# Will this change to a Trainium2 kernel pass its check?

The kernel runs 3 model parts in a row (unet, rnnt, qwen05) on the 8 cores of one Trainium2 chip. It is written with Tile and Bass and kept as a source tree under src/, which a build step joins into one file. The check builds it, runs it in the instruction-level simulator with the race detector on, and compares the outputs with a reference. The source before the change passes.

## The change

~~~diff
--- a/src/qwen05/layer.py
+++ b/src/qwen05/layer.py
@@ -25,14 +25,12 @@
         heads.run(k, p, b, norm.Beside(k, p, a, 2 * i + 1))
         k.table("Silu")
         up.run(k, p, a, w, FIRST)
-        during(i, "first")
         mixed.run(k, b, w, norm.Beside(k, p, b, 2 * i + 1))
         up.run(k, p, a, w, LAST)
-        during(i, "second")
         for t in range(2):
             down.run(k, a, w, t)
         up.run(k, p, b, w, FIRST)
-        during(i, "third")
+        during(i, "up")
         fold.run(k, p, a, 2 if i == 0 else None)
         if i:
             finish.run(k, a)
--- a/src/qwen05/norm.py
+++ b/src/qwen05/norm.py
@@ -15,15 +15,15 @@
         self.act, self.dve, self.pool = [], [h.x, h.norm, p.gains], [h.norm, k.c.neg_half]
     def behind(self, s, squared):
         s.dve.wait(s.act, squared)
-        for step in (1, 2):
+        for step in (0, 1):
             self.step(s, step)
     def step(self, s, step):
         v, h, n = self.k.nc.vector, self.h, self.h.norm
-        if step == 1:
+        if step == 0:
             s.dve.wait(s.dve, s.dve.up(v.tensor_scalar(out=n[:, 2:3], in0=n[:, 0:1], scalar1=1.0 / cf.C, scalar2=cf.EPS, op0=ALU.mult, op1=ALU.add)))
             s.pool.wait(s.dve, s.dve.up(v.tensor_scalar(out=n[:, 3:4], in0=n[:, 1:2], scalar1=1.0 / cf.C, scalar2=n[:, 2:3], op0=ALU.mult, op1=ALU.add)))
             self.rooted = roots.inverse(self.k, s, n[:, 4:5], n[:, 3:4])
-        elif step == 2:
+        elif step == 1:
             s.dve.wait(s.pool, self.rooted)
             done = s.dve.up(v.scalar_tensor_tensor(out=h.h[:], in0=h.x[:], scalar=n[:, 4:5], in1=self.p.gains[:, self.gain, :], op0=ALU.mult, op1=ALU.mult))
             s.finished(s.dve, done, h.h)
@@ -44,7 +44,7 @@
         if sums:
             at = cf.ROWS * h.g
             s.dve.wait(s.dve, s.dve.up(k.nc.vector.tensor_copy(h.norm[:, 0:2], sums[at : at + cf.ROWS, :])))
-        for step in (1, 2):
+        for step in (0, 1):
             alone.step(s, step)
     send(k, h)
 
--- a/src/schedule.py
+++ b/src/schedule.py
@@ -28,13 +28,9 @@
     def in_qwen(i, stage):
         if i == 0 and stage == "columns":
             rnnt_layer.send(k, r)
-        elif i == 0 and stage == "first":
-            send(qwen_load.attention(k, w[1], 1))
+        elif i == 0 and stage == "up":
             k.store(1, r.slots, range(4))
-        elif i == 0 and stage == "second":
-            send(qwen_load.mlp(k, w[1], 1)[:1])
-        elif i == 0 and stage == "third":
-            send(qwen_load.mlp(k, w[1], 1)[1:])
+            send(qwen_load.attention(k, w[1], 1) + qwen_load.mlp(k, w[1], 1))
     with tc.manual_schedule(), k.x.open(u.shared + r.shared + q.shared, MOVES):
         send(unet_load.first(k, u))
         k.table("Silu")
~~~

## Review

The diff moves the sends of qwen_load.attention and qwen_load.mlp for layer 1 from the points named "first", "second" and "third" to one point named "up" in src/schedule.py, which stands in src/qwen05/layer.py where "third" stood, and renumbers the norm steps. What do send, k.store and in_qwen touch in src/schedule.py, and in which order?

~~~text
$ cat -n src/schedule.py | sed -n '1,75p'
1	from src.common.kernel import Kernel
2	from src.qwen05 import layer as qwen_layer
3	from src.qwen05 import load as qwen_load
4	from src.qwen05 import plan as qwen_plan
5	from src.qwen05 import tables as qwen_tables
6	from src.rnnt import layer as rnnt_layer
7	from src.rnnt import load as rnnt_load
8	from src.rnnt import plan as rnnt_plan
9	from src.unet import layer as unet_layer
10	from src.unet import load as unet_load
11	from src.unet import plan as unet_plan
12	MOVES = 49
13	def run(tc, ins, outs):
14	    k = Kernel(tc, ins, outs)
15	    u, r, q = unet_plan.Plan(k), rnnt_plan.Plan(k), qwen_plan.Plan(k)
16	    w = [qwen_plan.Weights(k, i) for i in range(2)]
17	    send = k.stream.send
18	    def in_unet(stage):
19	        if stage == "conv1":
20	            send(unet_load.second(k, u))
21	            qwen_tables.fixed(k, q)
22	        elif stage == "conv2":
23	            send(unet_load.third(k, u) + qwen_load.vectors(k, q))
24	        elif stage == "heads":
25	            qwen_tables.loaded(k, q)
26	        elif stage == "project":
27	            send(rnnt_load.first(k, r) + rnnt_load.second(k, r))
28	    def in_qwen(i, stage):
29	        if i == 0 and stage == "columns":
30	            rnnt_layer.send(k, r)
31	        elif i == 0 and stage == "first":
32	            send(qwen_load.attention(k, w[1], 1))
33	            k.store(1, r.slots, range(4))
34	        elif i == 0 and stage == "second":
35	            send(qwen_load.mlp(k, w[1], 1)[:1])
36	        elif i == 0 and stage == "third":
37	            send(qwen_load.mlp(k, w[1], 1)[1:])
38	    with tc.manual_schedule(), k.x.open(u.shared + r.shared + q.shared, MOVES):
39	        send(unet_load.first(k, u))
40	        k.table("Silu")
41	        unet_layer.run(k, u, in_unet)
42	        send(rnnt_load.third(k, r))
43	        k.table("Sigmoid")
44	        rnnt_layer.steps(k, r, u.y, u.yrows)
45	        k.table("Exp")
46	        send(qwen_load.attention(k, w[0], 0))
47	        k.store(0, u.slots, range(6))
48	        rnnt_layer.mlp(k, r, q.halves, lambda: send(qwen_load.mlp(k, w[0], 0)))
49	        qwen_layer.run(k, q, w, r.sums, in_qwen)
50	        for h in q.halves:
51	            k.store(2, h.slots, h.tiles)
~~~

Those lines showed that send is k.stream.send, that w[1] is sent in three parts before the change, that k.store(1, r.slots) moves too, and that rnnt_layer.send runs at "columns". The hunk in src/qwen05/layer.py holds the during calls. In which order do heads, up, mixed, down and fold stand around them?

~~~text
$ cat -n src/qwen05/layer.py | sed -n '1,50p'
1	from src.qwen05 import columns
2	from src.qwen05 import down
3	from src.qwen05 import finish
4	from src.qwen05 import fold
5	from src.qwen05 import heads
6	from src.qwen05 import mixed
7	from src.qwen05 import norm
8	from src.qwen05 import project
9	from src.qwen05 import up
10	FIRST, LAST = slice(0, 3), slice(3, 5)
11	def run(k, p, weights, sums, during):
12	    a, b = p.halves
13	    for h in (a, b):
14	        norm.run(k, p, h, 0, sums)
15	    for i, w in enumerate(weights):
16	        if i == 0:
17	            columns.run(k, a)
18	            during(i, "columns")
19	        project.run(k, p, a, w, turned=True)
20	        if i:
21	            fold.run(k, p, b, 2 * i)
22	        heads.run(k, p, a)
23	        project.run(k, p, b, w)
24	        mixed.run(k, a, w)
25	        heads.run(k, p, b, norm.Beside(k, p, a, 2 * i + 1))
26	        k.table("Silu")
27	        up.run(k, p, a, w, FIRST)
28	        during(i, "first")
29	        mixed.run(k, b, w, norm.Beside(k, p, b, 2 * i + 1))
30	        up.run(k, p, a, w, LAST)
31	        during(i, "second")
32	        for t in range(2):
33	            down.run(k, a, w, t)
34	        up.run(k, p, b, w, FIRST)
35	        during(i, "third")
36	        fold.run(k, p, a, 2 if i == 0 else None)
37	        if i:
38	            finish.run(k, a)
39	        up.run(k, p, b, w, LAST)
40	        k.table("Exp")
41	        down.run(k, b, w, 0)
42	        if i == 0:
43	            columns.run(k, a)
44	        down.run(k, b, w, 1)
45	    fold.run(k, p, b)
46	    finish.run(k, b)
~~~

The diff calls send, which src/schedule.py line 17 binds to k.stream.send, and it moves k.store, with k built by Kernel at line 14. Where in src are the stream class, its send, the store function and the arena behind them defined?

~~~text
$ grep -rnE 'def send|def store|class |k\.stream|self\.stream|\.stream\.' src
src/qwen05/norm.py:12:class Beside:
src/qwen05/norm.py:30:class Nothing:
src/qwen05/norm.py:38:def send(k, h):
src/qwen05/plan.py:3:class Weights:
src/qwen05/plan.py:11:class Half:
src/qwen05/plan.py:32:class Plan:
src/qwen05/up.py:23:                    k.stream.open(nc.tensor.matmul(ps[0:n, 0, 0 : cf.HALF], lhsT=wt[:, 0, lo : lo + n], rhs=h.ht[:, 0, :], start=True, stop=False))
src/schedule.py:17:    send = k.stream.send
src/common/arena.py:29:class Arena:
src/common/arena.py:39:class Region:
src/common/stream.py:3:class Load(NamedTuple):
src/common/stream.py:9:class Stream:
src/common/stream.py:17:    def send(self, groups):
src/common/order.py:2:class Line:
src/common/order.py:14:class Lines:
src/common/consts.py:4:class Consts:
src/common/exchange.py:4:class Exchange:
src/common/exchange.py:16:    def send(self, dst, src, sem, pattern):
src/common/attend.py:7:class Item(NamedTuple):
src/common/kernel.py:7:class Kernel:
src/common/kernel.py:13:        self.stream, self.pid = stream.Stream(self), self.nc.sync.partition_id()
src/common/kernel.py:19:    def store(self, out, slots, blocks):
src/rnnt/down.py:22:def send(k, p):
src/rnnt/lstm.py:22:        k.stream.open(preload(k, p, 0))
src/rnnt/layer.py:20:def send(k, p):
src/rnnt/plan.py:4:class Plan:
src/rnnt/up.py:11:        k.stream.open(turn.blocks(k, banks(3), tiles[:1], n))
src/unet/project.py:28:                        k.stream.open(mm)
src/unet/plan.py:3:class Plan:
src/unet/leave.py:21:def send(k, p):
src/unet/conv.py:13:                    k.stream.open(mm)
src/unet/norms.py:13:def send(k, p, n):
src/build.py:43:class Module:
src/build.py:112:            self.edit(n.lineno, line.index(n.name.encode(), line.index(b"class " if isinstance(n, ast.ClassDef) else b"def ", n.col_offset) + 4), n.name, self.prefix + n.name)
~~~

The grep placed Stream and send in src/common/stream.py lines 9 and 17, and showed k.stream.open in src/qwen05/up.py line 23; layer.py showed mixed, up, down twice and up between "first" and the new point. How do send and open order a load against earlier readers, and does a merged send change a count?

~~~text
$ cat -n src/common/stream.py | sed -n '1,60p'
1	from typing import NamedTuple
2	RING = 4
3	class Load(NamedTuple):
4	    tensor: object
5	    out: object
6	    source: object
7	def whole(tensor, source):
8	    return Load(tensor, tensor[:], source)
9	class Stream:
10	    def __init__(self, k):
11	        self.tc, self.queue = k.tc, k.nc.sync
12	        self.ring = [k.tc.alloc_semaphore(f"load{i}") for i in range(RING)]
13	        self.gate, self.opened, self.turn = k.tc.alloc_semaphore("gate"), 0, 0
14	    def open(self, inst):
15	        inst.then_inc(self.gate, 1)
16	        self.opened += 1
17	    def send(self, groups):
18	        done, counts = {}, {}
19	        with self.tc.tile_critical(done=done):
20	            if self.opened:
21	                self.queue.wait_ge(self.gate, self.opened)
22	            for group in groups:
23	                sem = self.ring[self.turn % RING]
24	                self.turn += 1
25	                if counts.get(sem):
26	                    self.queue.wait_ge(sem, counts[sem])
27	                for load in group:
28	                    self.queue.dma_start(out=load.out, in_=load.source).then_inc(sem, 16)
29	                counts[sem] = counts.get(sem, 0) + 16 * len(group)
30	                done[(sem, counts[sem])] = [t[:] for t in {load.tensor.name: load.tensor for load in group}.values()]
~~~

Lines 14-30 showed that send waits for gate at opened, rotates four semaphores, and counts each from zero within one send; turn runs on from send to send, so merging leaves each group on its semaphore, while the wait of lines 25-26 then spans all the merged groups. Possible hazards: ring wait or reset inside one send, overwritten weights, late gate. Line 23 of src/qwen05/up.py raises gate. Which matmul raises it, and for which half and slice?

~~~text
$ cat -n src/qwen05/up.py | sed -n '1,50p'
1	from concourse import mybir
2	from src.common import matmul
3	from src.common import order
4	from src.qwen05 import columns
5	from src.qwen05 import config as cf
6	ACTF = mybir.ActivationFunctionType
7	def run(k, p, h, w, tiles):
8	    nc, hts = k.nc, cf.HT[tiles]
9	    pairs = [k.arena.pairs[(tiles.start + m) % 4] for m in range(len(hts))]
10	    first = tiles.start == 0
11	    pe, both = [w.gate, w.up, h.ht, *pairs], [*pairs, *p.sg]
12	    if first:
13	        pe += [*h.hrows, k.c.ident, *columns.pairs(k)]
14	        both += [h.ht, *columns.pairs(k)]
15	    with order.section(k, pe=pe, act=both, dve=[*both, h.hid]) as s:
16	        if first:
17	            columns.emit(k, s, h)
18	        pe, act, dve = s.pe.n, s.act.n, s.dve.n
19	        for m, (lo, n) in enumerate(hts):
20	            ps, sg, at = pairs[m], p.sg[m % 2], tiles.start + m
21	            for b, wt in enumerate((w.gate, w.up)):
22	                if m == b == 0:
23	                    k.stream.open(nc.tensor.matmul(ps[0:n, 0, 0 : cf.HALF], lhsT=wt[:, 0, lo : lo + n], rhs=h.ht[:, 0, :], start=True, stop=False))
24	                terms = ((wt[:, t, lo : lo + n], h.ht[:, t, :]) for t in range(int(m == b == 0), cf.KT))
25	                s.pe.up(matmul.accumulate(k, ps[0:n, b, 0 : cf.HALF], terms, start=not m == b == 0))
26	            if m >= 2:
27	                s.act.wait(s.dve, dve + m - 1)
28	            s.act.wait(s.pe, pe + 2 * m + 1)
29	            s.act.up(nc.scalar.activation(out=sg[0:n, :], in_=ps[0:n, 0, 0 : cf.HALF], func=ACTF.Silu))
30	            s.dve.wait(s.pe, pe + 2 * m + 2)
31	            s.dve.wait(s.act, act + m + 1)
32	            s.dve.up(nc.vector.tensor_mul(h.hid[0:n, at, :], sg[0:n, :], ps[0:n, 1, 0 : cf.HALF]))
~~~

Lines 21-23 showed that the first gate-weight matmul of every up section raises gate, so the last raise that the moved send waits for comes from that one matmul in the FIRST slice of half b. Weights, named in the hunk's w[1], is defined in src/qwen05/plan.py line 3. Where do the tiles of w[1] lie?

~~~text
$ cat -n src/qwen05/plan.py | sed -n '1,60p'
1	from src.common.arena import BF16, F32
2	from src.qwen05 import config as cf
3	class Weights:
4	    def __init__(self, k, i):
5	        put = k.arena.region(f"qwen weights {i}")
6	        self.layer = i
7	        self.q, self.k, self.v = (put(f"q{i}_w{n}", [128, 7, 128], BF16) for n in "qkv")
8	        self.o = put(f"q{i}_wo", [128, 7, cf.C], BF16)
9	        self.gate, self.up = put(f"q{i}_wg", [128, 7, cf.HID], BF16), put(f"q{i}_wu", [128, 7, cf.HID], BF16)
10	        self.down = put(f"q{i}_wd", [128, 5, cf.C], BF16)
11	class Half:
12	    def __init__(self, put, first, shared, slots, g):
13	        self.g, self.tiles = g, (2 * g, 2 * g + 1)
14	        name = lambda n: f"q{'ab'[g]}_{n}"
15	        self.x, self.h = put(name("x"), [cf.ROWS, cf.C], F32), put(name("h"), [cf.ROWS, cf.C], BF16)
16	        self.sq, self.norm = put(name("sq"), [cf.ROWS, cf.C], BF16), put(name("norm"), [cf.ROWS, 8], F32)
17	        self.hrows = [first(name(f"hrows{t}"), [128, cf.C], BF16) for t in range(2)]
18	        self.ht = put(name("ht"), [128, 7, cf.HALF], BF16)
19	        self.raw = [put(name(f"raw{i}"), [128, cf.HALF], BF16) for i in range(2)]
20	        self.t1 = [put(name(f"t1{i}"), [128, cf.HALF], BF16) for i in range(2)]
21	        self.t2 = [put(name(f"t2{i}"), [128, cf.HALF], BF16) for i in range(2)]
22	        self.q, self.k = put(name("q"), [128, cf.HALF], BF16), put(name("k"), [128, cf.HALF], BF16)
23	        self.v = put(name("v"), [128, 2, 128], BF16)
24	        self.soft = put(name("soft"), [128, 4, 4], F32)
25	        self.mix = [put(name(f"mix{t}"), [128, 128], BF16) for t in range(2)]
26	        self.mixes, self.mixt = shared(name("mixes"), [cf.ROWS, 8, 128], BF16), put(name("mixt"), [128, 7, cf.ROWS], BF16)
27	        self.hid = put(name("hid"), [128, 5, cf.HALF], BF16)
28	        self.part = [put(name(f"part{t}"), [128, cf.C], BF16) for t in range(2)]
29	        self.parts = [shared(name(f"parts{t}"), [128, cf.C], BF16) for t in range(2)]
30	        self.slots = slots(name("slots"), [cf.ROWS, 8, cf.C], BF16)
31	        self.shared = [*self.hrows, self.mixes, *self.parts, self.slots]
32	class Plan:
33	    def __init__(self, k):
34	        put = k.arena.region("tables")
35	        self.mask, self.perm = put("q_mask", [128, 128], BF16), put("q_perm", [128, 128], BF16)
36	        self.same, self.fold = put("q_same", [128, 16], F32), put("q_fold", [128, 2, cf.ROWS], BF16)
37	        self.cos, self.sin = put("q_cos", [128, cf.T], BF16), put("q_sin", [128, cf.T], BF16)
38	        self.gains = put("q_gains", [cf.ROWS, 4, cf.C], BF16)
39	        self.bv = put("q_bv", [128, 2, 128], BF16)
40	        self.rows, self.cols = put("q_rows", [4, 128], BF16), put("q_cols", [128, 4], F32)
41	        put = k.arena.region("angles")
42	        self.angles = [put(f"q_angle{i}", [128, 4, 32], BF16) for i in range(2)]
43	        self.angles4 = [put(f"q_angle4{i}", [128, 4, 4, 32], BF16) for i in range(2)]
44	        places = [k.arena.region(f"qwen half {g}") for g in range(2)]
45	        put = places[1]
46	        self.p = [put(f"q_p{i}", [128, 512], BF16) for i in range(2)]
47	        self.pt = [put(f"q_pt{i}", [128, 512], BF16) for i in range(2)]
48	        self.sg = [put(f"q_sg{i}", [128, cf.HALF], F32) for i in range(2)]
49	        others = [k.arena.region(f"qwen {name}") for name in ("first", "shared", "slots")]
50	        self.halves = [Half(place, *others, g) for g, place in enumerate(places)]
51	        self.shared = [t for h in self.halves for t in h.shared]
~~~

Lines 3-10 showed that each Weights uses the region named "qwen weights" plus its index from k.arena.region, with Arena in src/common/arena.py line 29. The hazard of overlap is still open. Where does that region lie, and who shares its bytes?

~~~text
$ cat -n src/common/arena.py | sed -n '1,75p'
1	from concourse import mybir
2	F32, BF16 = mybir.dt.float32, mybir.dt.bfloat16
3	BYTES = {F32: 4, BF16: 2}
4	BANK = 512
5	KB = 1024
6	SIZE = 207 * KB + 512
7	REGIONS = {
8	    "consts": (0, 1.75),
9	    "tables": (1.75, 12.5),
10	    "unet weights": (12.5, 27.5),
11	    "rnnt rows": (12.5, 15.25),
12	    "qwen first": (15.25, 22.5),
13	    "rnnt weights": (27.5, 109),
14	    "unet gathers": (54, 62),
15	    "unet convs": (62, 68.5),
16	    "qwen weights 1": (27.5, 70.5),
17	    "qwen half 0": (70.75, 97.75),
18	    "qwen shared": (97.75, 109),
19	    "qwen half 1": (109, 141.5),
20	    "unet work": (109, 145.5),
21	    "rnnt work": (109, 141.5),
22	    "rnnt vectors": (145.5, 151.5),
23	    "rnnt slots": (141.5, 151.75),
24	    "unet slots": (151.75, 161.75),
25	    "qwen weights 0": (162, 205),
26	    "angles": (205, 207.5),
27	    "qwen slots": (162, 190),
28	}
29	class Arena:
30	    def __init__(self, tc):
31	        self.nc = tc.nc
32	        self.slab = self.nc.alloc_sbuf_tensor("arena", [128, SIZE], mybir.dt.uint8)
33	        self.base = self.nc.sbuf_base - SIZE
34	        self.pairs = [self.nc.alloc_psum_tensor(f"banks{i}", [128, 2, BANK], F32) for i in range(4)]
35	    def banks(self, n):
36	        return self.pairs[n // 2][:, n % 2, :]
37	    def region(self, name):
38	        return Region(self, *(int(kb * KB) for kb in REGIONS[name]))
39	class Region:
40	    def __init__(self, arena, at, end):
41	        self.arena, self.at, self.end = arena, at, end
42	    def __call__(self, name, shape, dtype):
43	        size = BYTES[dtype]
44	        for n in shape[1:]:
45	            size *= n
46	        at, self.at = self.at, self.at + -(-size // 32) * 32
47	        assert at % 32 == 0 and self.at <= self.end, (name, self.at / KB, self.end / KB)
48	        return self.arena.nc.alloc_sbuf_tensor_at(name, list(shape), dtype, offset=self.arena.base + at)
~~~

Lines 7-28 place qwen weights 1 at 27.5-70.5 KB, inside rnnt weights and across unet gathers and unet convs, while qwen weights 0 lies at 162-205 KB and shares bytes only with qwen slots among those entries; release ordering was not shown. The src/qwen05/norm.py hunks renumber steps. Who calls step, and what does Beside guard?

~~~text
$ cat -n src/qwen05/norm.py | sed -n '1,60p'
1	from concourse import mybir
2	from src.common import order
3	from src.common import roots
4	from src.qwen05 import config as cf
5	ALU, ACTF = mybir.AluOpType, mybir.ActivationFunctionType
6	def squares(k, s, h, ready):
7	    for b in range(2):
8	        cols = slice(b * cf.WIDE, (b + 1) * cf.WIDE)
9	        s.act.wait(s.dve, ready[b])
10	        n = s.act.up(k.nc.scalar.activation(out=h.sq[:, cols], in_=h.x[:, cols], func=ACTF.Square, accum_out=h.norm[:, b : b + 1]))
11	    return n
12	class Beside:
13	    def __init__(self, k, p, h, gain):
14	        self.k, self.p, self.h, self.gain = k, p, h, gain
15	        self.act, self.dve, self.pool = [], [h.x, h.norm, p.gains], [h.norm, k.c.neg_half]
16	    def behind(self, s, squared):
17	        s.dve.wait(s.act, squared)
18	        for step in (1, 2):
19	            self.step(s, step)
20	    def step(self, s, step):
21	        v, h, n = self.k.nc.vector, self.h, self.h.norm
22	        if step == 1:
23	            s.dve.wait(s.dve, s.dve.up(v.tensor_scalar(out=n[:, 2:3], in0=n[:, 0:1], scalar1=1.0 / cf.C, scalar2=cf.EPS, op0=ALU.mult, op1=ALU.add)))
24	            s.pool.wait(s.dve, s.dve.up(v.tensor_scalar(out=n[:, 3:4], in0=n[:, 1:2], scalar1=1.0 / cf.C, scalar2=n[:, 2:3], op0=ALU.mult, op1=ALU.add)))
25	            self.rooted = roots.inverse(self.k, s, n[:, 4:5], n[:, 3:4])
26	        elif step == 2:
27	            s.dve.wait(s.pool, self.rooted)
28	            done = s.dve.up(v.scalar_tensor_tensor(out=h.h[:], in0=h.x[:], scalar=n[:, 4:5], in1=self.p.gains[:, self.gain, :], op0=ALU.mult, op1=ALU.mult))
29	            s.finished(s.dve, done, h.h)
30	class Nothing:
31	    dve = pool = ()
32	    def step(self, s, step):
33	        pass
34	    behind = step
35	def section(k, other, pe, act, dve):
36	    pool = {"pool": other.pool} if other.pool else {}
37	    return order.section(k, pe=pe, act=act, dve=[*dve, *other.dve], **pool)
38	def send(k, h):
39	    for i, out in enumerate(h.hrows):
40	        k.x.gather(out[:], h.h[16 * i : 16 * i + 16, :], "R s c -> S (R s) c")
41	def run(k, p, h, gain, sums=None):
42	    alone = Beside(k, p, h, gain)
43	    with order.section(k, dve=alone.dve + ([sums] if sums else []), pool=alone.pool) as s:
44	        if sums:
45	            at = cf.ROWS * h.g
46	            s.dve.wait(s.dve, s.dve.up(k.nc.vector.tensor_copy(h.norm[:, 0:2], sums[at : at + cf.ROWS, :])))
47	        for step in (1, 2):
48	            alone.step(s, step)
49	    send(k, h)
~~~

Lines 12-49 showed that step 1 starts the reciprocal root, step 2 waits for it and writes h.h, and that the sections list h.x, h.norm and gains; other callers were not in those lines. Which calls in src pass a step or behind?

~~~text
$ grep -rnE '\.step\(|\.behind\(|Beside|for step|range\(.*\bstep|qwen_load|def (attention|mlp|first|second|third)|"gate"|down\b.*whole|whole\(' src
src/qwen05/norm.py:12:class Beside:
src/qwen05/norm.py:18:        for step in (1, 2):
src/qwen05/norm.py:19:            self.step(s, step)
src/qwen05/norm.py:42:    alone = Beside(k, p, h, gain)
src/qwen05/norm.py:47:        for step in (1, 2):
src/qwen05/norm.py:48:            alone.step(s, step)
src/qwen05/layer.py:25:        heads.run(k, p, b, norm.Beside(k, p, a, 2 * i + 1))
src/qwen05/layer.py:29:        mixed.run(k, b, w, norm.Beside(k, p, b, 2 * i + 1))
src/qwen05/mixed.py:17:        then.behind(s, norm.squares(k, s, h, (2, 3)))
src/qwen05/fold.py:6:    then = norm.Nothing() if last else norm.Beside(k, p, h, gain)
src/qwen05/fold.py:17:            then.behind(s, norm.squares(k, s, h, (1, 2)))
src/qwen05/load.py:6:def attention(k, w, i):
src/qwen05/load.py:10:    loads += [whole(w.k, ins["w_k"][i].rearrange(TILES, p=128)), whole(w.v, ins["w_v"][i].rearrange(TILES, p=128))]
src/qwen05/load.py:15:def mlp(k, w, i):
src/qwen05/load.py:17:    groups = [[whole(t, ins[n][i].rearrange(TILES, p=128))] for t, n in ((w.gate, "w_gate"), (w.up, "w_up"))]
src/qwen05/load.py:29:    return [loads + [whole(t, ins[n][:, :].rearrange("(i p) c -> p i c", p=128)) for t, n in zip(p.angles, ("cos", "sin"))]]
src/schedule.py:3:from src.qwen05 import load as qwen_load
src/schedule.py:23:            send(unet_load.third(k, u) + qwen_load.vectors(k, q))
src/schedule.py:32:            send(qwen_load.attention(k, w[1], 1))
src/schedule.py:35:            send(qwen_load.mlp(k, w[1], 1)[:1])
src/schedule.py:37:            send(qwen_load.mlp(k, w[1], 1)[1:])
src/schedule.py:46:        send(qwen_load.attention(k, w[0], 0))
src/schedule.py:48:        rnnt_layer.mlp(k, r, q.halves, lambda: send(qwen_load.mlp(k, w[0], 0)))
src/common/stream.py:7:def whole(tensor, source):
src/common/stream.py:13:        self.gate, self.opened, self.turn = k.tc.alloc_semaphore("gate"), 0, 0
src/common/attend.py:18:    for step in range(total + 2):
src/rnnt/layer.py:13:def mlp(k, p, halves, during):
src/rnnt/load.py:6:def first(k, p):
src/rnnt/load.py:13:    loads += [whole(t, ins[n][:, :]) for t, n in zip(p.hc, ("h0", "c0"))]
src/rnnt/load.py:15:def second(k, p):
src/rnnt/load.py:17:def third(k, p):
src/unet/load.py:5:def first(k, p):
src/unet/load.py:8:    x = whole(p.xs, ins["x"][:, :].rearrange("(n p) c -> p n c", n=6))
src/unet/load.py:9:    return [[x], rows, [whole(p.w1, ins["w_c1"][:, :, :].rearrange("j (p k) c -> p j k c", k=cf.KT))]]
src/unet/load.py:10:def second(k, p):
src/unet/load.py:11:    return [[whole(p.w2, k.group("unet_")["w_c2"][:, :, :].rearrange("j (p k) c -> p j k c", k=cf.KT))]]
src/unet/load.py:12:def third(k, p):
src/unet/load.py:24:    return [loads, weights, [whole(p.wo, ins["w_o"][:, :].rearrange("(r p) c -> p r c", p=128))]]
src/unet/norms.py:20:def first(k, p):
src/unet/norms.py:31:def second(k, p, pair):
(41 lines in all)
~~~

The grep listed fold.py line 17 and mixed.py line 17 using behind, and src/common/attend.py line 18 looping over step; 40 of 41 lines were printed. With steps now 0 and 1, the chain starts one step sooner. Does the attend loop put DVE waits on a value that comes later?

~~~text
$ cat -n src/common/attend.py | sed -n '1,60p'
1	from typing import NamedTuple
2	from concourse import mybir
3	from src.common import matmul
4	from src.common import turn
5	from src.common.arena import BF16
6	ALU, ACTF, AX = mybir.AluOpType, mybir.ActivationFunctionType, mybir.AxisListType
7	class Item(NamedTuple):
8	    q: object
9	    keys: list
10	    shape: tuple
11	    masked: bool
12	    values: list
13	    out: object
14	def run(k, s, items, p, pt, soft, mask, beside=lambda s, step: None):
15	    nc, pairs, banks = k.nc, k.arena.pairs, k.arena.banks
16	    total = len(items)
17	    scored, peaks, exps, turned, copied, inverse, mixed, done = ([None] * total for _ in range(8))
18	    for step in range(total + 2):
19	        n = step
20	        if n < total:
21	            it, ps, rows = items[n], pairs[n % 2], items[n].q.shape[1]
22	            (count, width), w = it.shape, soft[0:rows, n, :]
23	            view = ps[0:rows, 0:count, 0:width]
24	            if n >= 2:
25	                s.pe.wait(s.act, exps[n - 2])
26	            for x, (b, at, keys) in enumerate(it.keys):
27	                more = it.masked and x == len(it.keys) - 1
28	                mm = nc.tensor.matmul(ps[0:rows, b, at : at + keys.shape[1]], lhsT=it.q, rhs=keys, start=True, stop=not more)
29	            if it.masked:
30	                mm = nc.tensor.matmul(ps[:, 0, width - 128 : width], lhsT=k.c.ident[:], rhs=mask, start=False, stop=True)
31	            scored[n] = s.pe.up(mm)
32	            s.dve.wait(s.pe, scored[n])
33	            peaks[n] = s.dve.up(nc.vector.tensor_reduce(out=w[:, 0:1], in_=view, axis=AX.XY, op=ALU.max, negate=True))
34	            s.act.wait(s.dve, peaks[n])
35	            if n >= 2:
36	                s.act.wait(s.pe, turned[n - 2])
37	            out = p[n % 2][0:rows, 0 : width * count].rearrange("p (b c) -> p b c", c=width)
38	            exps[n] = s.act.up(nc.scalar.activation(out=out, in_=view, func=ACTF.Exp, bias=w[:, 0:1], scale=1.0, accum_out=w[:, 1:2]))
39	        beside(s, step)
40	        n = step - 1
41	        if 0 <= n < total:
42	            it, ps, rows = items[n], banks(4 + n % 2).bitcast(BF16), items[n].q.shape[1]
43	            tiles, w = len(it.values), soft[0:rows, n, :]
44	            s.pe.wait(s.act, exps[n])
45	            if n >= 2:
46	                s.pe.wait(*copied[n - 2])
47	            turned[n] = s.pe.up(turn.blocks(k, banks(4 + n % 2), [p[n % 2][0:rows, r * 128 : r * 128 + 128] for r in range(tiles)], rows))
48	            s.dve.wait(s.act, exps[n])
49	            inverse[n] = s.dve.up(nc.vector.reciprocal(w[:, 2:3], w[:, 1:2]))
50	            line, copy = (s.dve, nc.vector.tensor_copy) if n % 3 == 1 else (s.act, nc.scalar.copy)
51	            line.wait(s.pe, turned[n])
52	            copied[n] = line, line.up(copy(pt[n % 2][:, 0 : tiles * rows], ps[:, 0 : tiles * rows]))
53	        n = step - 2
54	        if n >= 0:
55	            it, rows = items[n], items[n].q.shape[1]
56	            ps, w = banks(6 + n % 2)[0:rows, 0:64], soft[0:rows, n, :]
57	            if n >= 2:
58	                s.pe.wait(s.dve, done[n - 2])
59	            s.pe.wait(*copied[n])
60	            mixed[n] = s.pe.up(matmul.accumulate(k, ps, ((pt[n % 2][:, r * rows : r * rows + rows], v) for r, v in enumerate(it.values))))
~~~

Lines 18-52 call beside each step and record counts as they grow; step 0 falls after item 0's peak and exponent, so no printed wait needs a later value. Still open: groups returned by src/qwen05/load.py against RING 4, and how store and Exchange wait for r.slots. Which semaphores, groups and waits do they use?

~~~text
$ grep -rnE 'groups|return \[?loads|loads = |alloc_semaphore|tile_critical|wait_ge|then_inc|def store|r\.slots|k\.store|for n in blocks|blocks\)|clear|dma_start|def (gather|open|scatter|send)|self\.sems|self\.left' src
src/qwen05/norm.py:38:def send(k, h):
src/qwen05/load.py:7:    ins, loads = k.group("qwen05_"), []
src/qwen05/load.py:14:    return [loads, out]
src/qwen05/load.py:17:    groups = [[whole(t, ins[n][i].rearrange(TILES, p=128))] for t, n in ((w.gate, "w_gate"), (w.up, "w_up"))]
src/qwen05/load.py:19:    return groups + [[first, Load(w.down, w.down[0:96, 4, :], ins["w_down"][i, 512:608, :])]]
src/qwen05/load.py:21:    ins, loads = k.group("qwen05_"), []
src/qwen05/load.py:29:    return [loads + [whole(t, ins[n][:, :].rearrange("(i p) c -> p i c", p=128)) for t, n in zip(p.angles, ("cos", "sin"))]]
src/schedule.py:33:            k.store(1, r.slots, range(4))
src/schedule.py:47:        k.store(0, u.slots, range(6))
src/schedule.py:51:            k.store(2, h.slots, h.tiles)
src/common/stream.py:12:        self.ring = [k.tc.alloc_semaphore(f"load{i}") for i in range(RING)]
src/common/stream.py:13:        self.gate, self.opened, self.turn = k.tc.alloc_semaphore("gate"), 0, 0
src/common/stream.py:14:    def open(self, inst):
src/common/stream.py:15:        inst.then_inc(self.gate, 1)
src/common/stream.py:17:    def send(self, groups):
src/common/stream.py:19:        with self.tc.tile_critical(done=done):
src/common/stream.py:21:                self.queue.wait_ge(self.gate, self.opened)
src/common/stream.py:22:            for group in groups:
src/common/stream.py:26:                    self.queue.wait_ge(sem, counts[sem])
src/common/stream.py:28:                    self.queue.dma_start(out=load.out, in_=load.source).then_inc(sem, 16)
src/common/order.py:4:        self.engine, self.sem, self.n = engine, tc.alloc_semaphore(name), 0
src/common/order.py:6:        inst.then_inc(self.sem, 1)
src/common/order.py:11:            self.engine.wait_ge(other.sem, n)
src/common/order.py:28:    with k.tc.tile_critical(done=done):
src/common/consts.py:9:        self.groups = put("groups", [80, 80], F32)
src/common/consts.py:17:        wide = self.groups[:].rearrange("p (g i) -> p g i", i=20)
src/common/consts.py:18:        g.memset(self.groups[:], 1.0 / 20)
src/common/consts.py:21:        g.tensor_tensor(out=self.centers[:], in0=self.ident32[0:80, 0:80], in1=self.groups[:], op=ALU.subtract)
src/common/exchange.py:8:    def open(self, outs, moves):
src/common/exchange.py:9:        with self.k.tc.collective(replica_groups=GROUPS, shared_outs=[t[:] for t in outs], sems=RING + moves) as self.cc:
src/common/exchange.py:16:    def send(self, dst, src, sem, pattern):
src/common/exchange.py:22:    def gather(self, out, in_, pattern, hold=False):
src/common/exchange.py:24:    def scatter(self, out, in_, pattern):
src/common/groupnorm.py:22:    done = s.pe.up(nc.tensor.matmul(ps[0:80, 1:2], lhsT=k.c.groups[:], rhs=var, start=True, stop=True))
src/common/kernel.py:19:    def store(self, out, slots, blocks):
src/common/kernel.py:21:        for i, n in enumerate(blocks):
src/common/kernel.py:22:            self.nc.sync.dma_start(out=rows[n], in_=slots[i * 16 : i * 16 + 16, :, :])
src/rnnt/down.py:22:def send(k, p):
src/rnnt/layer.py:20:def send(k, p):
src/rnnt/load.py:14:    return [loads, matrix(p.w_in, ins["w_in"])]
(47 lines in all)
~~~

The load.py lines showed two attention groups (loads, out) and three mlp groups, so 2+3=5 exceeds RING 4 and down reuses the qkv semaphore inside one send, behind the queue wait of stream.py line 26. Exchange opens RING + moves semaphores. What do the docs say of tile_critical's done counts?

~~~text
$ grep -rnE 'tile_critical|done=|`done`|manual_schedule' docs
(library or docs, not printed)
~~~

The docs lines in 02-tile.md showed that done values count from a section's entry, so sections may share a semaphore, and that a tile under several keys needs all of them; whether in-body waits rebase likewise was not shown. Does the changed kernel pass the check?

## Verdict

1. The change sends both attention and mlp for layer 1 once, after up FIRST of half b (layer.py 34-35), moves k.store(1, r.slots) there, and numbers norm steps 0 and 1.
2. Memory: qwen weights 1 takes 27.5-70.5 KB inside rnnt weights (arena.py 13, 16). Send waits for gate at opened (stream.py 20-21), raised, among others, by the first gate-weight matmul of each up section (up.py 22-23). The new point is two up sections later than "first", one later than "second" and in the place of "third", so the wait covers more for the groups sent at the first two; that matmul stands ahead of the send, so no cycle appears.
3. Semaphores: attention returns two groups (load.py 14), mlp three (17, 19). Five exceed RING 4, so down shares the semaphore of the first group. Line 26 makes the queue wait for that group's count before down is issued, so the first count cannot mix both groups, provided that wait counts from section entry as done values do. That rebasing was not read and stays open, but is likely. This weighs most.
4. Store: rnnt slots at 141.5-151.75 KB shares bytes with unet work and rnnt vectors (arena.py 20, 22, 23), likely dead by then; their last users were not read.
5. Norm: attend.py 39 calls beside at every step from 0. The root starts at 0, its wait and h.h at 1, in the same order; attend records its counts dynamically.
6. Likely outcome: the check passes.

Forecast: passes.

## The check

~~~text
tile_stack_unet_rnnt_qwen05.py: 50 modules, 1312 lines
Relative error of output 0 in the simulator: 2.676e-03
Relative error of output 1 in the simulator: 3.648e-03
Relative error of output 2 in the simulator: 4.122e-03
1 passed
~~~

## What the pass rests on

The check passed on all three outputs; it did not show why. Candidate guard: the ring wait at stream.py lines 25-26, since five groups share four semaphores. The docs grep pointed to 02-tile.md line 147. Do lines 135-175 say whether in-body waits also count from section entry?

~~~text
$ cat -n docs/trainium-docs/programming-models/02-tile.md | sed -n '130,176p'
(library or docs, not printed)
~~~

The src grep printed only parts of src/qwen05/load.py, with line 14 returning loads and out, and line 19 appending the down group. The ring wait's count depends on how many loads each group holds. How many loads does the first attention group hold, and what is in the group called out?

~~~text
$ cat -n src/qwen05/load.py | sed -n '1,30p'
1	from concourse import bass
2	from src.common.stream import Load, whole
3	TILES = "(k p) c -> p k c"
4	def heads(k):
5	    return k.pid % 7
6	def attention(k, w, i):
7	    ins, loads = k.group("qwen05_"), []
8	    for j in range(2):
9	        loads.append(Load(w.q, w.q[:, :, j * 64 : j * 64 + 64], ins["w_q"][i].rearrange(TILES, p=128)[:, :, bass.ds(heads(k) * 64 + 448 * j, 64)]))
10	    loads += [whole(w.k, ins["w_k"][i].rearrange(TILES, p=128)), whole(w.v, ins["w_v"][i].rearrange(TILES, p=128))]
11	    out = []
12	    for j in range(2):
13	        out.append(Load(w.o, w.o[64 * j : 64 * j + 64, :, :], ins["w_o"][i, 448 * j : 448 * j + 448, :].rearrange("(r d) c -> d r c", d=64)))
14	    return [loads, out]
15	def mlp(k, w, i):
16	    ins = k.group("qwen05_")
17	    groups = [[whole(t, ins[n][i].rearrange(TILES, p=128))] for t, n in ((w.gate, "w_gate"), (w.up, "w_up"))]
18	    first = Load(w.down, w.down[:, 0:4, :], ins["w_down"][i, 0:512, :].rearrange("(m p) c -> p m c", p=128))
19	    return groups + [[first, Load(w.down, w.down[0:96, 4, :], ins["w_down"][i, 512:608, :])]]
20	def vectors(k, p):
21	    ins, loads = k.group("qwen05_"), []
22	    for i in range(2):
23	        for j in range(2):
24	            loads.append(Load(p.rows, p.rows[2 * i : 2 * i + 1, j * 64 : j * 64 + 64], ins["b_q"][i : i + 1, bass.ds(heads(k) * 64 + 448 * j, 64)]))
25	        loads.append(Load(p.rows, p.rows[2 * i + 1 : 2 * i + 2, :], ins["b_k"][i : i + 1, :]))
26	        loads.append(Load(p.bv, p.bv[:, i, :], ins["b_v"][i].partition_broadcast(128)))
27	    for n, (name, i) in enumerate((("g_a", 0), ("g_m", 0), ("g_a", 1), ("g_m", 1))):
28	        loads.append(Load(p.gains, p.gains[:, n, :], ins[name][i].partition_broadcast(32)))
29	    return [loads + [whole(t, ins[n][:, :].rearrange("(i p) c -> p i c", p=128)) for t, n in zip(p.angles, ("cos", "sin"))]]
~~~

Yes: line 157 of 02-tile.md says that Tile adds the entry count of a listed semaphore to a body's own wait_ge, so stream.py line 26 is rebased. load.py lines 8-10 give the first group four loads and line 19 gives the down group two, on one semaphore. Does the check fail once lines 25-26 are gone?

Lines 25-26 of src/common/stream.py keep the sync queue from issuing the fifth group (w.down, two loads) until the first group (w.q, w.k, w.v, four loads) has brought its shared semaphore to 64 = 4 x 16 over entry. Without them both groups are in flight on one semaphore, with a total of 96 = 6 x 16, and the value 64 listed for the first group's tiles can be met by increments of either group. A later wait for w.q, w.k or w.v should then raise a semaphore race.

~~~diff
--- a/src/common/stream.py
+++ b/src/common/stream.py
@@ -22,8 +22,6 @@
             for group in groups:
                 sem = self.ring[self.turn % RING]
                 self.turn += 1
-                if counts.get(sem):
-                    self.queue.wait_ge(sem, counts[sem])
                 for load in group:
                     self.queue.dma_start(out=load.out, in_=load.source).then_inc(sem, 16)
                 counts[sem] = counts.get(sem, 0) + 16 * len(group)
~~~

The build should succeed and the race detector should stop the run with SemaphoreRace on one of the load semaphores, at a wait for the first group's count that increments from the w.down loads can also meet.

~~~text
tile_stack_unet_rnnt_qwen05.py: 50 modules, 1310 lines
E   concourse.bass_interp.WorkerRaceCondition: Worker process crashed during simulation: 1 (exit code 1), 2 (exit code 1), 3 (exit code 1), 5 (exit code 1), 6 (exit code 1), 7 (exit code 1), 8 (exit code 1)
E   Worker 1 raised bass_rust.SemaphoreRace: PE (I-6162) waits for semaphore $108 load3 >= 416, which can be met by SP (I-2799) (incremented it to 368), SP (I-2800) (incremented it to 384), SP (I-2801) (incremented it to 400), SP (I-2802) (incremented it to 416) and also by SP (I-2801) (incremented it to 400), SP (I-2802) (incremented it to 416), SP (I-2807) (incremented it to 432), SP (I-2808) (incremented it to 448): on hardware the wait may pass after either.
E   (The other workers' errors are in this exception's `raised`, and on stderr.)
1 failed
~~~

## Why

The changed kernel sends five groups of loads for w[1] in one call, while RING in src/common/stream.py is 4. The fifth group, two loads of w.down, therefore shares a semaphore with the first, four loads of w.q, w.k and w.v. Lines 25-26 make the sync queue wait for the first group's count before it issues the fifth. With those lines removed, the run failed: a PE wait for load3 >= 416 could be met by four increments up to 416, and also by a set reaching 448. The runs do not isolate the gate wait, the moved store or the renumbered norm steps. In these runs, two load groups on one semaphore within one send passed with a queue wait for the first group's count between them, and failed with SemaphoreRace without it.

Read before the verdict: src/schedule.py:1-75, src/qwen05/layer.py:1-50, src/common/stream.py:1-60, src/qwen05/up.py:1-50, src/qwen05/plan.py:1-60, src/common/arena.py:1-75, src/qwen05/norm.py:1-60, src/common/attend.py:1-60.
